# Will this change to a Trainium2 kernel pass its check?

The kernel runs 3 model parts in a row (jina, sd15, granite350) on the 8 cores of one Trainium2 chip. It is written with Tile and Bass and kept as a source tree under src/, which a build step joins into one file. The check builds it, runs it in the instruction-level simulator with the race detector on, and compares the outputs with a reference. The source before the change passes.

## The change

~~~diff
--- a/src/jina/qkv.py
+++ b/src/jina/qkv.py
@@ -4,10 +4,7 @@
 ACT, ALU = mybir.ActivationFunctionType, mybir.AluOpType
 def project(k):
     t, ps, c = k.jina, k.ps, k.const
-    used = (
-        *t.x, t.x_t, t.wk, t.wq, t.wc, t.k_ab, t.kq_c, *t.q, c.eye, c.ones, c.raw[0], c.vec[0], c.slope_row,
-        ps.P0, ps.P1, ps.b4, ps.b5, ps.b7,
-    )
+    used = (*t.x, t.x_t, t.wk, t.wq, t.k_ab, *t.q[:2], c.eye, c.ones, c.raw[0], c.vec[0], c.slope_row, ps.P0, ps.b4, ps.b5, ps.b7)
     with Section(k, "j_qkv", *used) as s:
         left = _turn(k, s, 0, None)
         for i in range(6):
@@ -18,27 +15,29 @@
                 k.pe.wait_ge(s.ACT, turned[0])
                 k.pe.wait_ge(s.DVE, turned[1])
             at = slice(128 * i, 128 * i + 128)
-            for bank, w in ((ps.P0, t.wk), (ps.P1, t.wc)):
-                last = mm.acc(k, bank[:, at], ((w[:, f, :], t.x_t[:, f, at]) for f in range(6)))
-            n = s.pe(last)
-            if i == 1:
+            n = s.pe(mm.acc(k, ps.P0[:, at], ((t.wk[:, f, :], t.x_t[:, f, at]) for f in range(6))))
+            if i == 3:
                 _columns(k, s)
-            if i == 3:
                 _leave(k, s, n, 0, 512)
         mine = bass.ds(k.pe_parity * 384, 384)
         q = s.pe(mm.acc(k, ps.b4[:, 0:384], ((t.wq[:, f, :], t.x_t[:, f, mine]) for f in range(6))))
-        a = _leave(k, s, n, 512, 768)
-        bias = lambda i, rows: vectors.column(k, "jina_b_q", i)[rows]
+        _leave(k, s, n, 512, 768)
         k.dve.wait_ge(s.PE, q)
         for h, rows in enumerate((slice(0, 64), slice(64, 128))):
-            s.dve(k.dve.tensor_scalar(out=t.q[h][rows, :], in0=ps.b4[rows, 0:384], scalar1=bias(0, rows), scalar2=0.125, op0=ALU.add, op1=ALU.mult))
-        k.act.wait_ge(s.ACT, a)
-        s.act(k.act.activation(out=t.q[2][0:64, :], in_=ps.P1[64:128, 0:768], func=ACT.Identity, bias=c.vec[0][0:64, 6:7], scale=0.125))
-def values(k):
-    t, ps = k.jina, k.ps
-    banks = (ps.b6, ps.b7, ps.b5)
-    with Section(k, "j_values", t.x_t, t.wv, t.v, *banks) as s:
-        for i, bank in enumerate(banks):
+            bias = vectors.column(k, "jina_b_q", 0)[rows]
+            s.dve(k.dve.tensor_scalar(out=t.q[h][rows, :], in0=ps.b4[rows, 0:384], scalar1=bias, scalar2=0.125, op0=ALU.add, op1=ALU.mult))
+def third(k):
+    t, ps, vec = k.jina, k.ps, k.const.vec[0]
+    with Section(k, "j_third", t.x_t, t.wc, t.wv, t.kq_c, t.q[2], t.v, vec, ps.b4, ps.b5, ps.b6, ps.b7) as s:
+        for bank, a, b in ((ps.b6, 0, 512), (ps.b7, 512, 768)):
+            n = s.pe(mm.acc(k, bank[:, 0 : b - a], ((t.wc[:, f, :], t.x_t[:, f, a:b]) for f in range(6))))
+            k.act.wait_ge(s.PE, n)
+            s.act(k.act.activation(out=t.kq_c[:, a:b], in_=bank[:, 0 : b - a], func=ACT.Identity, bias=vectors.column(k, "jina_b_k", 1)))
+            q = dict(in_=bank[64:128, 0 : b - a], func=ACT.Identity, bias=vec[0:64, 6:7], scale=0.125)
+            left = s.act(k.act.activation(out=t.q[2][0:64, a:b], **q))
+        for i, bank in enumerate((ps.b4, ps.b5, ps.b6)):
+            if i == 2:
+                k.pe.wait_ge(s.ACT, left)
             for j in range(2):
                 block = slice(128 * (2 * i + j), 128 * (2 * i + j) + 128)
                 last = mm.acc(k, bank[:, 192 * j : 192 * j + 192], ((t.x_t[:, f, block], t.wv[:, f, :]) for f in range(6)))
@@ -74,9 +73,7 @@
             d = s.dve(k.dve.tensor_copy(out=t.x_t[:, 4:6, at], in_=src))
     return a, d
 def _leave(k, s, n, lo, hi):
-    t, ps = k.jina, k.ps
+    t = k.jina
     k.dve.wait_ge(s.PE, n)
-    s.dve(k.dve.tensor_scalar(out=t.k_ab[:, lo:hi], in0=ps.P0[:, lo:hi], scalar1=vectors.column(k, "jina_b_k", 0), scalar2=None, op0=ALU.add))
-    k.act.wait_ge(s.PE, n)
-    return s.act(k.act.activation(out=t.kq_c[:, lo:hi], in_=ps.P1[:, lo:hi], func=ACT.Identity, bias=vectors.column(k, "jina_b_k", 1)))
+    s.dve(k.dve.tensor_scalar(out=t.k_ab[:, lo:hi], in0=k.ps.P0[:, lo:hi], scalar1=vectors.column(k, "jina_b_k", 0), scalar2=None, op0=ALU.add))
 
--- a/src/schedule.py
+++ b/src/schedule.py
@@ -61,7 +61,6 @@
     s_load.cross(k, None)
     j_qkv.project(k)
     j_attend.biases(k)
-    vectors.make(k, 1, ps.b7)
 def _keys(k):
     next(k.keys)
 def _drip(k, n):
@@ -80,7 +79,7 @@
         if n >= 2:
             j_attend.leave(k, u[n - 2])
         if n == 0:
-            j_qkv.values(k)
+            j_qkv.third(k)
         if n == 7:
             g_load.past_keys(k, 0, token.drop(k))
         if 1 <= n < 10:
@@ -95,6 +94,7 @@
     crit, rest = t.crit, t.rest
     k.keys = g_keys.drip(k)
     _attention(k)
+    vectors.make(k, 1, ps.b6)
     j_mixer.own_rows(k)
     j_mixer.project(k, crit)
     _norm(k, j_mixer.job(k, crit, "a"), lambda: warm(k, ps.P1, 3, 512))
@@ -184,12 +184,11 @@
     norm.rms(k, g_project.job(k, "m"))
     exchange.gather(k, every, t.h[:].rearrange(FLAT))
     norm.finish(k, j_mixer.job(k, rest, "m"))
+    rows_out.turn(k, rest.y_t, rest.y, 6, 64, ps.P0)
+    rows_out.send(k, "j_rest", rest.y, 64, 768, k.outs[0][256:768, :])
     ffn.table(k, ffn.TANH)
-    warm(k, ps.b7, 3)
     ffn.whole(k, g_feed.net(k), (ps.P1, ps.b6, ps.b7), ((ps.b6[:], 0), (ps.b7[:], 0)))
     exchange.scatter(k, sums, every)
-    rows_out.turn(k, rest.y_t, rest.y, 6, 64, ps.P0)
-    rows_out.send(k, "j_rest", rest.y, 64, 768, k.outs[0][256:768, :])
     g_feed.total(k)
     rows_out.turn(k, t.y_t, t.y, 8, 16, ps.P1)
     rows_out.send(k, "g", t.y, 16, 1024, k.outs[2][:, :], parity=False, stream=None)
~~~

## Review

The diff splits j_qkv.project, adds third with banks b4 to b7, and moves vectors.make and two rows_out calls. From the first hunk, in lines 1-80 of src/jina/qkv.py: which waits and bank writers stand around project, values and _leave before the change?

~~~text
$ cat -n src/jina/qkv.py | sed -n '1,80p'
1	from concourse import bass, mybir
2	from src.common import mm, vectors
3	from src.common.section import Section
4	ACT, ALU = mybir.ActivationFunctionType, mybir.AluOpType
5	def project(k):
6	    t, ps, c = k.jina, k.ps, k.const
7	    used = (
8	        *t.x, t.x_t, t.wk, t.wq, t.wc, t.k_ab, t.kq_c, *t.q, c.eye, c.ones, c.raw[0], c.vec[0], c.slope_row,
9	        ps.P0, ps.P1, ps.b4, ps.b5, ps.b7,
10	    )
11	    with Section(k, "j_qkv", *used) as s:
12	        left = _turn(k, s, 0, None)
13	        for i in range(6):
14	            turned = left
15	            if i < 5:
16	                left = _turn(k, s, i + 1, turned)
17	            else:
18	                k.pe.wait_ge(s.ACT, turned[0])
19	                k.pe.wait_ge(s.DVE, turned[1])
20	            at = slice(128 * i, 128 * i + 128)
21	            for bank, w in ((ps.P0, t.wk), (ps.P1, t.wc)):
22	                last = mm.acc(k, bank[:, at], ((w[:, f, :], t.x_t[:, f, at]) for f in range(6)))
23	            n = s.pe(last)
24	            if i == 1:
25	                _columns(k, s)
26	            if i == 3:
27	                _leave(k, s, n, 0, 512)
28	        mine = bass.ds(k.pe_parity * 384, 384)
29	        q = s.pe(mm.acc(k, ps.b4[:, 0:384], ((t.wq[:, f, :], t.x_t[:, f, mine]) for f in range(6))))
30	        a = _leave(k, s, n, 512, 768)
31	        bias = lambda i, rows: vectors.column(k, "jina_b_q", i)[rows]
32	        k.dve.wait_ge(s.PE, q)
33	        for h, rows in enumerate((slice(0, 64), slice(64, 128))):
34	            s.dve(k.dve.tensor_scalar(out=t.q[h][rows, :], in0=ps.b4[rows, 0:384], scalar1=bias(0, rows), scalar2=0.125, op0=ALU.add, op1=ALU.mult))
35	        k.act.wait_ge(s.ACT, a)
36	        s.act(k.act.activation(out=t.q[2][0:64, :], in_=ps.P1[64:128, 0:768], func=ACT.Identity, bias=c.vec[0][0:64, 6:7], scale=0.125))
37	def values(k):
38	    t, ps = k.jina, k.ps
39	    banks = (ps.b6, ps.b7, ps.b5)
40	    with Section(k, "j_values", t.x_t, t.wv, t.v, *banks) as s:
41	        for i, bank in enumerate(banks):
42	            for j in range(2):
43	                block = slice(128 * (2 * i + j), 128 * (2 * i + j) + 128)
44	                last = mm.acc(k, bank[:, 192 * j : 192 * j + 192], ((t.x_t[:, f, block], t.wv[:, f, :]) for f in range(6)))
45	            n = s.pe(last)
46	            k.act.wait_ge(s.PE, n)
47	            s.act(k.act.copy(out=t.v[:, 384 * i : 384 * i + 384], in_=bank[:, 0:384]))
48	def _columns(k, s):
49	    c, bank, slope = k.const, k.ps.b7, k.jina.slope
50	    mm.turn(k, bank[:, 0:8], c.raw[0][:], c.eye[:, 0:8])
51	    n = s.pe(k.pe.matmul(bank[:, 8:11], lhsT=c.ones[0:1, :], rhs=c.slope_row[:], start=True, stop=True))
52	    k.dve.wait_ge(s.PE, n)
53	    s.dve(k.dve.tensor_copy(out=c.vec[0][:, 0:6], in_=bank[:, 0:6]))
54	    s.dve(k.dve.tensor_scalar(out=c.vec[0][:, 6:8], in0=bank[:, 1:3], scalar1=0.125, scalar2=None, op0=ALU.mult))
55	    d = s.dve(k.dve.tensor_scalar(out=slope[:], in0=bank[:, 8:11], scalar1=-1.0, scalar2=None, op0=ALU.mult))
56	    s.out(s.DVE, d, slope)
57	    k.pe.wait_ge(s.DVE, d)
58	def _turn(k, s, i, left):
59	    t, ps = k.jina, k.ps
60	    if left:
61	        k.pe.wait_ge(s.ACT, left[0])
62	        k.pe.wait_ge(s.DVE, left[1])
63	    at = slice(128 * i, 128 * i + 128)
64	    for bank, first, count in ((ps.b4, 0, 4), (ps.b5, 4, 2)):
65	        for f in range(count):
66	            last = mm.turn(k, bank[:, 128 * f : 128 * f + 128], t.x[i][:, 128 * (first + f) : 128 * (first + f) + 128], k.const.eye[:])
67	        n = s.pe(last)
68	        src = bank[:, 0 : 128 * count].rearrange("p (f r) -> p f r", f=count)
69	        if first == 0:
70	            k.act.wait_ge(s.PE, n)
71	            a = s.act(k.act.copy(out=t.x_t[:, 0:4, at], in_=src))
72	        else:
73	            k.dve.wait_ge(s.PE, n)
74	            d = s.dve(k.dve.tensor_copy(out=t.x_t[:, 4:6, at], in_=src))
75	    return a, d
76	def _leave(k, s, n, lo, hi):
77	    t, ps = k.jina, k.ps
78	    k.dve.wait_ge(s.PE, n)
79	    s.dve(k.dve.tensor_scalar(out=t.k_ab[:, lo:hi], in0=ps.P0[:, lo:hi], scalar1=vectors.column(k, "jina_b_k", 0), scalar2=None, op0=ALU.add))
80	    k.act.wait_ge(s.PE, n)
~~~

Before the change, _columns ran at i == 1 (lines 24-25), and _leave at i == 3 waited on a PE count issued after line 57's PE wait. The diff puts _columns at i == 3 after n is taken, so one hazard is line 79 reading vec[0] just written on DVE at 53. Others: bank b6 and b7 sharing, the moved vectors.make, the moved rows_out. Where is Section defined and what does it order?

~~~text
$ grep -rnE '.*' src/common/section.py
1:class Section:
2:    def __init__(self, k, name, *used):
3:        self.used, self.ended, self.done, self.total = used, [], {}, {}
4:        self.PE, self.ACT, self.DVE, self.POOL = k.sems
5:        self._body = k.tc.tile_critical(name=name, done=self.done)
6:    def __enter__(self):
7:        self._body.__enter__()
8:        return self
9:    def __exit__(self, kind, *rest):
10:        if kind is None:
11:            for sem, n in self.total.items():
12:                self.done.setdefault((sem, n), []).extend(t[:] for t in self.used)
13:        return self._body.__exit__(kind, *rest)
14:    def out(self, sem, count, *tensors):
15:        self.done.setdefault((sem, count), []).extend(t[:] for t in tensors)
16:    def _count(self, sem, inst):
17:        inst.then_inc(sem, 1)
18:        self.total[sem] = self.total.get(sem, 0) + 1
19:        return self.total[sem]
20:    def pe(self, inst):
21:        return self._count(self.PE, inst)
22:    def act(self, inst):
23:        return self._count(self.ACT, inst)
24:    def dve(self, inst):
25:        return self._count(self.DVE, inst)
26:    def pool(self, inst):
27:        return self._count(self.POOL, inst)
~~~

Section opens a tile_critical with a done dict (line 5) and lists its tiles there at semaphore counts (lines 12 and 15); its counting methods (lines 16-27) add increments and no wait, so DVE to DVE order is sought in the explicit waits. Following the DVE write at src/jina/qkv.py:53 and the DVE read at 79: do the docs say whether two instructions of one engine are ordered in memory without a semaphore wait?

~~~text
$ grep -rnE '[Ss]ame[- ]engine|same queue|pipelin|program order|in-order|in order' docs
(library or docs, not printed)
~~~

The reading of Section left open whether one engine orders its own writes and reads. From line 79 of src/jina/qkv.py, which takes vectors.column as scalar1: which tile and column does vectors.column return, and where does vectors.make put its bank and waits?

~~~text
$ grep -rnE '.*' src/common/vectors.py
1:from src.common import mm
2:from src.common.section import Section
3:REPEATED = ("granite350_cos", "granite350_sin")
4:def table(*tiles):
5:    rows = {}
6:    for tile, layer in enumerate(tiles):
7:        at = 0
8:        for name, widths in layer:
9:            rows[name] = (tile, at, widths)
10:            at += len(widths)
11:        assert at <= 128, at
12:    return rows
13:def load(k, names, queue):
14:    loads = []
15:    for name in names:
16:        tile, at, widths = k.vec_rows[name]
17:        raw, src, done = k.const.raw[tile], k.ins[name], 0
18:        if name in REPEATED:
19:            loads.append((raw, raw[at : at + 1, :].rearrange("a (i w) -> a i w", w=32), src[:, :].unsqueeze(1).to_broadcast([1, 4, 32])))
20:        elif len(set(widths)) == 1:
21:            loads.append((raw, raw[at : at + len(widths), 0 : widths[0]], src[:].rearrange("(a w) -> a w", w=widths[0])))
22:        else:
23:            for i, w in enumerate(widths):
24:                loads.append((raw, raw[at + i : at + i + 1, 0:w], src[done : done + w].unsqueeze(0)))
25:                done += w
26:    k.stream.load("load_vectors", loads, queue)
27:def make(k, tile, bank):
28:    c = k.const
29:    with Section(k, "vectors", c.raw[tile], c.eye, c.vec[tile], bank) as s:
30:        cols = c.vec[tile].shape[1]
31:        n = s.pe(mm.turn(k, bank[:, 0:cols], c.raw[tile][:], c.eye[:, 0:cols]))
32:        k.act.wait_ge(s.PE, n)
33:        s.act(k.act.copy(out=c.vec[tile][:], in_=bank[:, 0:cols]))
34:def tile_of(k, name):
35:    return k.const.vec[k.vec_rows[name][0]]
36:def column(k, name, i=0, rows=128):
37:    tile, at, _ = k.vec_rows[name]
38:    return k.const.vec[tile][0:rows, at + i : at + i + 1]
39:def columns(k, name, count, n):
40:    tile, at, _ = k.vec_rows[name]
(41 lines in all)
~~~

column returns a slice of vec[tile] by vec_rows (vectors.py:36-38). The docs search pointed to docs/trainium-docs/engines/02-vector-engine.md lines 313-325, which say the gap after a DVE instruction does not make a read after write safe. What ordering does that page require between a DVE write and a scalar operand read by a later DVE instruction?

~~~text
$ cat -n docs/trainium-docs/engines/02-vector-engine.md | sed -n '312,332p'
(library or docs, not printed)
~~~

vectors.make writes vec[tile] through ACT at vectors.py:33; vec_rows stays undefined in the lines seen. From the names jina_b_k, jina_b_q and vec_rows in qkv.py and vectors.py: where is vec_rows set, and which lines read vec tile 1 or the slope?

~~~text
$ grep -rnE 'jina_b_k|jina_b_q|vec_rows|vectors\.make|raw\[|vec\[|vectors\.table|\.slope\b|j_qkv\.' src
src/schedule.py:31:    k.vec_rows = vectors.table(jina.HEAD_VECTORS, jina.VECTORS, sd15.VECTORS + granite.VECTORS)
src/schedule.py:62:    j_qkv.project(k)
src/schedule.py:64:    vectors.make(k, 1, ps.b7)
src/schedule.py:83:            j_qkv.values(k)
src/schedule.py:113:    vectors.make(k, 2, ps.b4)
src/common/vectors.py:16:        tile, at, widths = k.vec_rows[name]
src/common/vectors.py:17:        raw, src, done = k.const.raw[tile], k.ins[name], 0
src/common/vectors.py:19:            loads.append((raw, raw[at : at + 1, :].rearrange("a (i w) -> a i w", w=32), src[:, :].unsqueeze(1).to_broadcast([1, 4, 32])))
src/common/vectors.py:21:            loads.append((raw, raw[at : at + len(widths), 0 : widths[0]], src[:].rearrange("(a w) -> a w", w=widths[0])))
src/common/vectors.py:24:                loads.append((raw, raw[at + i : at + i + 1, 0:w], src[done : done + w].unsqueeze(0)))
src/common/vectors.py:29:    with Section(k, "vectors", c.raw[tile], c.eye, c.vec[tile], bank) as s:
src/common/vectors.py:30:        cols = c.vec[tile].shape[1]
src/common/vectors.py:31:        n = s.pe(mm.turn(k, bank[:, 0:cols], c.raw[tile][:], c.eye[:, 0:cols]))
src/common/vectors.py:33:        s.act(k.act.copy(out=c.vec[tile][:], in_=bank[:, 0:cols]))
src/common/vectors.py:35:    return k.const.vec[k.vec_rows[name][0]]
src/common/vectors.py:37:    tile, at, _ = k.vec_rows[name]
src/common/vectors.py:38:    return k.const.vec[tile][0:rows, at + i : at + i + 1]
src/common/vectors.py:40:    tile, at, _ = k.vec_rows[name]
src/common/vectors.py:41:    return k.const.vec[tile][:, at : at + count].unsqueeze(2).to_broadcast([128, count, n])
src/jina/plan.py:25:    t.slope = r.place("j_slope", [128, 3], F32)
src/jina/mixer.py:11:    with Section(k, "j_own", t.xo, t.xo_t, bank, eye, k.const.vec[1]) as s:
src/jina/mixer.py:49:    with Section(k, "j_bias_down", p.x1, k.const.vec[1]) as s:
src/jina/attend.py:15:    with Section(k, "j_bias", t.gap, t.slope) as s:
src/jina/attend.py:17:            n = s.pool(k.pool.tensor_scalar(out=t.bias[c][:], in0=gap, scalar1=t.slope[:, c : c + 1], scalar2=None, op0=ALU.mult))
src/jina/attend.py:71:    with Section(k, "j_mix", t.v, bank, *([k.const.vec[0], p.mix] if u.c else [])) as s:
src/jina/qkv.py:8:        *t.x, t.x_t, t.wk, t.wq, t.wc, t.k_ab, t.kq_c, *t.q, c.eye, c.ones, c.raw[0], c.vec[0], c.slope_row,
src/jina/qkv.py:31:        bias = lambda i, rows: vectors.column(k, "jina_b_q", i)[rows]
src/jina/qkv.py:36:        s.act(k.act.activation(out=t.q[2][0:64, :], in_=ps.P1[64:128, 0:768], func=ACT.Identity, bias=c.vec[0][0:64, 6:7], scale=0.125))
src/jina/qkv.py:49:    c, bank, slope = k.const, k.ps.b7, k.jina.slope
src/jina/qkv.py:50:    mm.turn(k, bank[:, 0:8], c.raw[0][:], c.eye[:, 0:8])
src/jina/qkv.py:53:    s.dve(k.dve.tensor_copy(out=c.vec[0][:, 0:6], in_=bank[:, 0:6]))
src/jina/qkv.py:54:    s.dve(k.dve.tensor_scalar(out=c.vec[0][:, 6:8], in0=bank[:, 1:3], scalar1=0.125, scalar2=None, op0=ALU.mult))
src/jina/qkv.py:79:    s.dve(k.dve.tensor_scalar(out=t.k_ab[:, lo:hi], in0=ps.P0[:, lo:hi], scalar1=vectors.column(k, "jina_b_k", 0), scalar2=None, op0=ALU.add))
src/jina/qkv.py:81:    return s.act(k.act.activation(out=t.kq_c[:, lo:hi], in_=ps.P1[:, lo:hi], func=ACT.Identity, bias=vectors.column(k, "jina_b_k", 1)))
src/sd15/cross.py:24:    with Section(k, "s_bias", t.x, k.const.vec[2]) as s:
src/sd15/own.py:16:    with Section(k, "s_residual", y0, t.x, k.const.vec[2]) as s:
src/granite/keys.py:33:    with Section(k, "g_rotation", t.rot, t.shift, t.q2, c.eye, c.vec[2]) as s:
~~~

The vector page says the gap gives no visibility, though in the cases it measured one intervening DVE instruction was enough; lines 54 and 55 of qkv.py stand between 53 and 79. vec_rows is set at schedule.py:31; no printed line gives the columns yet. The page points on to a section from line 331: does it say what two unheld Vector instructions may overlap on?

~~~text
$ cat -n docs/trainium-docs/engines/02-vector-engine.md | sed -n '331,360p'
(library or docs, not printed)
~~~

The printed lines do not show how the simulator's race detector treats one engine's own instructions, which decides line 53 against line 79. From the words race detector and the same-engine rule on the vector page: where in lib/concourse is the detector described, and does it order instructions by engine or by semaphore?

~~~text
$ grep -rnE '[Rr]ace.?[Dd]etect|[Ss]ame.engine|relaxed.order|strict.order|detect_race|happens.before' lib/concourse
(library or docs, not printed)
~~~

That section covers held and hanging instructions, not the visibility of a write; the lib search pointed to race_detector.pyi, a stub whose class RaceDetector starts at line 112, without its rule shown. From the phrase race detector on the vector page: do the docs state whether it accepts a same-engine read after write that intervening instructions alone separate?

~~~text
$ grep -rnE 'race detector.*(engine|wait|order)|(read[- ]after[- ]write|RAW|stale).*(engine|semaphore|wait|op)' docs
(library or docs, not printed)
~~~

The search pointed to 04-gpsimd-engine.md lines 142-145, where the detector is said to report an unwaited pair of a narrower kind: a Pool instruction reading partitions that another Q7 core wrote in the Pool instruction just before. To settle line 53 against line 79 the bytes must overlap. From jina.HEAD_VECTORS at schedule.py:31: which rows do jina_b_k and jina_b_q take, and is column jina_b_k 0 within 0:6?

~~~text
$ grep -rnE 'VECTORS\b|"jina_b_|"jina_.*\(128|b_k|b_q' src/jina
src/jina/config.py:6:    **{f"jina_b_{x}": (HEADS4,) for x in "qkv"},
src/jina/config.py:9:    **{f"jina_b_{x}": (ALL,) for x in ("gate", "up")},
src/jina/config.py:12:HEAD_VECTORS = [(f"jina_b_{x}", (128, 64)) for x in "qkv"]
src/jina/config.py:13:VECTORS = [
src/jina/config.py:14:    *((f"jina_{x}", (128,) * 6) for x in ("b_o", "g_a", "b_a", "b_down", "g_m", "b_m")),
src/jina/config.py:15:    *((f"jina_b_{x}", (128,) * 3) for x in ("gate", "up")),
src/jina/mixer.py:22:                out=t.xo_t[:, tiles], in0=bank[:, 0:288].rearrange("p (m r) -> p m r", m=3), in1=vectors.columns(k, "jina_b_o", TILES, 96)[:, tiles], op=ALU.add
src/jina/mixer.py:46:        gain=f"jina_g_{x}", bias=f"jina_b_{x}", eps=EPS, outs=outs,
src/jina/mixer.py:50:        s.dve(k.dve.tensor_tensor(out=p.x1[:], in0=p.x1[:], in1=vectors.columns(k, "jina_b_down", TILES, p.part.rows), op=ALU.add))
src/jina/attend.py:84:            s.act(k.act.activation(out=dst[rows, :, to : to + half], in_=src, func=ACT.Identity, bias=vectors.column(k, "jina_b_v", chunk)[rows]))
src/jina/qkv.py:31:        bias = lambda i, rows: vectors.column(k, "jina_b_q", i)[rows]
src/jina/qkv.py:79:    s.dve(k.dve.tensor_scalar(out=t.k_ab[:, lo:hi], in0=ps.P0[:, lo:hi], scalar1=vectors.column(k, "jina_b_k", 0), scalar2=None, op0=ALU.add))
src/jina/qkv.py:81:    return s.act(k.act.activation(out=t.kq_c[:, lo:hi], in_=ps.P1[:, lo:hi], func=ACT.Identity, bias=vectors.column(k, "jina_b_k", 1)))
~~~

config.py:12 and vectors.py:6-10 place jina_b_q in columns 0-1 and jina_b_k in 2-3, so line 79 reads column 2, which line 53 writes. The new order lets line 79's wait name a PE count from before _columns. Following the detector question to the programming pages: does one engine's issue order, or an intervening instruction, satisfy it?

~~~text
$ grep -rnE 'detector|[Ss]ame[- ]engine|own semaphore|own earlier|intervening' docs/trainium-docs/programming-models
(library or docs, not printed)
~~~

The programming pages point to 01-bass.md line 203, which calls same-engine waits often required; the lines found gave no detector rule for intervening instructions. The earlier search named 04-gpsimd-engine.md lines 142-145 for the unwaited pair. Does that passage tie the detector's report to waits alone, which decides line 53 against line 79?

~~~text
$ cat -n docs/trainium-docs/engines/04-gpsimd-engine.md | sed -n '132,150p'
(library or docs, not printed)
~~~

The passage ties the detector's report to a missing wait, though for Pool; its rule for DVE was not printed. Column 2 of vec[0] is written at qkv.py:53 and read at 79; between them only PE waits on a DVE count (line 57), DVE does not. Open: the q[2] order against attention, banks b4 to b7 in third, and the later vectors.make and rows_out. Does the run report that pair?

## Verdict

1. The change moves _columns from i == 1 to i == 3, directly before _leave(k, s, n, 0, 512), after n is taken. It also splits off third and moves vectors.make and rows_out.
2. config.py:12 with vectors.py:6-10 puts jina_b_k 0 in column 2 of vec[0]. qkv.py:53 writes columns 0-5 on DVE; line 79 reads column 2 on DVE as a scalar.
3. Before: line 57 made PE wait for DVE count d at i == 1. PE then issued the matmuls of i == 2 and i == 3, and line 78 waited for that later count n, so the write was complete before the read.
4. Now: n precedes _columns on PE, so line 78 is no longer behind line 57. Line 52 waits on PE before the write, not after it. Lines 54-55 only stand between. Section's counting methods (section.py:16-27) add increments, no wait.
5. The second _leave takes n of i == 5, issued after line 57, so it stays ordered.
6. 02-vector-engine.md:325 asks raw Bass for a semaphore on such a dependency, though in the cases it measured on hardware one intervening DVE instruction was enough. The detector likely counts waits alone; its DVE rule was not read.
7. Open, weighed lower: q[2] before attention's use, banks in third, the moved vectors.make and rows_out.
8. The risk at 53 against 79 weighs most: a data race.

Forecast: data race.

## The check

~~~text
tile_stack_jina_sd15_granite350.py: 36 modules, 1520 lines
E   concourse.bass_interp.WorkerRaceCondition: Worker process crashed during simulation: 1 (exit code 1), 2 (exit code 1), 3 (exit code 1), 4 (exit code 1), 5 (exit code 1), 6 (exit code 1), 7 (exit code 1), 8 (exit code 1)
E   Worker 1 raised bass_rust.RaceCondition: Single-core race (core 0)
E   READ(timed_kernel/vec0_102) without proper synchronization with prior op WRITE(timed_kernel/vec0_102) which is DVE instruction #14, but this READ is only synchronized with DVE instructions through #12.
E   Prior Instruction I-537 : DVE TensorCopy wait:S[pe_count]>=15 out=[dt.float32@timed_kernel/vec0_102_set:[[8, 128], [1, 6]]] in=[dt.float32@b7_set:[[512, 128], [1, 6]]]  update:S[dve_count]++1 layer=timed_kernel
E   Current Instruction I-542 : DVE TensorScalarPtr wait:S[pe_count]>=14 out=[dt.bfloat16@timed_kernel/j_k_ab_120_set:[[768, 128], [1, 512]]] in=[dt.float32@P0_set:[[1024, 128], [1, 512]], dt.float32@timed_kernel/vec0_102_set+2:[[8, 128], [1, 1]]] op0=AluOpType.add reverse0=False op1=AluOpType.bypass reverse1=False apply_transpose=False is_tensor_scalar_addr=False is_scalar_tensor_tensor=False is_tensor_tensor_scan=False negate_second_output=False  update:S[dve_count]++1 layer=timed_kernel
E   Prior WRITE AP: PhysicalAccessPattern(ap=[[8, 128], [1, 6]], offset=0, dtype=dt.float32, dynamic_ap_info=None, memref='timed_kernel/vec0_102', memsetref='timed_kernel/vec0_102_set', shape_register=None, bass_ap=None)
E   Current READ AP: PhysicalAccessPattern(ap=[[8, 128], [1, 1]], offset=2, dtype=dt.float32, dynamic_ap_info=None, memref='timed_kernel/vec0_102', memsetref='timed_kernel/vec0_102_set', shape_register=None, bass_ap=None)
E   Shadow view of prior WRITE:134
E   Shadow view of current READ:152
E   Prior Instruction Traceback:
E     File "test_sim_stack_jina_sd15_granite350.py", line 1161, in test_tile_stack_jina_sd15_granite350
E       _rtest()
E     File "test_sim_stack_jina_sd15_granite350.py", line 867, in test_tile_stack_jina_sd15_granite350
E       _ret = tile_stack_jina_sd15_granite350_kernel(tc, ins, outs)
E     File "src/main.py:8, in tile_stack_jina_sd15_granite350_kernel
E       schedule__run(tc, ins, outs)
E     File "src/schedule.py:33, in schedule__run
E       schedule___begin(k)
E     File "src/schedule.py:62, in schedule___begin
E       jina_qkv__project(k)
E     File "src/jina/qkv.py:20, in jina_qkv__project
E       jina_qkv___columns(k, s)
E     File "src/jina/qkv.py:52, in jina_qkv___columns
E       s.dve(k.dve.tensor_copy(out=c.vec[0][:, 0:6], in_=bank[:, 0:6]))
E   Current Instruction Traceback:
E     File "test_sim_stack_jina_sd15_granite350.py", line 1161, in test_tile_stack_jina_sd15_granite350
E       _rtest()
E     File "test_sim_stack_jina_sd15_granite350.py", line 867, in test_tile_stack_jina_sd15_granite350
E       _ret = tile_stack_jina_sd15_granite350_kernel(tc, ins, outs)
E     File "src/main.py:8, in tile_stack_jina_sd15_granite350_kernel
E       schedule__run(tc, ins, outs)
E     File "src/schedule.py:33, in schedule__run
E       schedule___begin(k)
E     File "src/schedule.py:62, in schedule___begin
E       jina_qkv__project(k)
E     File "src/jina/qkv.py:21, in jina_qkv__project
E       jina_qkv___leave(k, s, n, 0, 512)
E     File "src/jina/qkv.py:78, in jina_qkv___leave
E       s.dve(k.dve.tensor_scalar(out=t.k_ab[:, lo:hi], in0=k.ps.P0[:, lo:hi], scalar1=common_vectors__column(k, "jina_b_k", 0), scalar2=None, op0=jina_qkv__ALU.add))
E   caused by RuntimeError: in instruction I-542: OpDebugInfo(OpDebugInfoData { op_name: None, tensorizer_id: None, filename: Some("tile_stack_jina_sd15_granite350.py"), lineno: Some(1036), bass_funcname: Some("jina_qkv___leave"), kernel_name: Some("test_tile_stack_jina_sd15_granite350:timed_kernel"), 
E   (The other workers' errors are in this exception's `raised`, and on stderr.)
1 failed
~~~

## Finding the cause

The run reported the pair asked about: DVE write of vec0 columns 0-5 against the read at offset 2, the read holding pe_count 14 and the write 15. From the first hunk: how do the changed loop, _columns and _leave stand in src/jina/qkv.py now, and which lines would take the missing wait?

~~~text
$ cat -n src/jina/qkv.py | sed -n '5,64p'
5	def project(k):
6	    t, ps, c = k.jina, k.ps, k.const
7	    used = (*t.x, t.x_t, t.wk, t.wq, t.k_ab, *t.q[:2], c.eye, c.ones, c.raw[0], c.vec[0], c.slope_row, ps.P0, ps.b4, ps.b5, ps.b7)
8	    with Section(k, "j_qkv", *used) as s:
9	        left = _turn(k, s, 0, None)
10	        for i in range(6):
11	            turned = left
12	            if i < 5:
13	                left = _turn(k, s, i + 1, turned)
14	            else:
15	                k.pe.wait_ge(s.ACT, turned[0])
16	                k.pe.wait_ge(s.DVE, turned[1])
17	            at = slice(128 * i, 128 * i + 128)
18	            n = s.pe(mm.acc(k, ps.P0[:, at], ((t.wk[:, f, :], t.x_t[:, f, at]) for f in range(6))))
19	            if i == 3:
20	                _columns(k, s)
21	                _leave(k, s, n, 0, 512)
22	        mine = bass.ds(k.pe_parity * 384, 384)
23	        q = s.pe(mm.acc(k, ps.b4[:, 0:384], ((t.wq[:, f, :], t.x_t[:, f, mine]) for f in range(6))))
24	        _leave(k, s, n, 512, 768)
25	        k.dve.wait_ge(s.PE, q)
26	        for h, rows in enumerate((slice(0, 64), slice(64, 128))):
27	            bias = vectors.column(k, "jina_b_q", 0)[rows]
28	            s.dve(k.dve.tensor_scalar(out=t.q[h][rows, :], in0=ps.b4[rows, 0:384], scalar1=bias, scalar2=0.125, op0=ALU.add, op1=ALU.mult))
29	def third(k):
30	    t, ps, vec = k.jina, k.ps, k.const.vec[0]
31	    with Section(k, "j_third", t.x_t, t.wc, t.wv, t.kq_c, t.q[2], t.v, vec, ps.b4, ps.b5, ps.b6, ps.b7) as s:
32	        for bank, a, b in ((ps.b6, 0, 512), (ps.b7, 512, 768)):
33	            n = s.pe(mm.acc(k, bank[:, 0 : b - a], ((t.wc[:, f, :], t.x_t[:, f, a:b]) for f in range(6))))
34	            k.act.wait_ge(s.PE, n)
35	            s.act(k.act.activation(out=t.kq_c[:, a:b], in_=bank[:, 0 : b - a], func=ACT.Identity, bias=vectors.column(k, "jina_b_k", 1)))
36	            q = dict(in_=bank[64:128, 0 : b - a], func=ACT.Identity, bias=vec[0:64, 6:7], scale=0.125)
37	            left = s.act(k.act.activation(out=t.q[2][0:64, a:b], **q))
38	        for i, bank in enumerate((ps.b4, ps.b5, ps.b6)):
39	            if i == 2:
40	                k.pe.wait_ge(s.ACT, left)
41	            for j in range(2):
42	                block = slice(128 * (2 * i + j), 128 * (2 * i + j) + 128)
43	                last = mm.acc(k, bank[:, 192 * j : 192 * j + 192], ((t.x_t[:, f, block], t.wv[:, f, :]) for f in range(6)))
44	            n = s.pe(last)
45	            k.act.wait_ge(s.PE, n)
46	            s.act(k.act.copy(out=t.v[:, 384 * i : 384 * i + 384], in_=bank[:, 0:384]))
47	def _columns(k, s):
48	    c, bank, slope = k.const, k.ps.b7, k.jina.slope
49	    mm.turn(k, bank[:, 0:8], c.raw[0][:], c.eye[:, 0:8])
50	    n = s.pe(k.pe.matmul(bank[:, 8:11], lhsT=c.ones[0:1, :], rhs=c.slope_row[:], start=True, stop=True))
51	    k.dve.wait_ge(s.PE, n)
52	    s.dve(k.dve.tensor_copy(out=c.vec[0][:, 0:6], in_=bank[:, 0:6]))
53	    s.dve(k.dve.tensor_scalar(out=c.vec[0][:, 6:8], in0=bank[:, 1:3], scalar1=0.125, scalar2=None, op0=ALU.mult))
54	    d = s.dve(k.dve.tensor_scalar(out=slope[:], in0=bank[:, 8:11], scalar1=-1.0, scalar2=None, op0=ALU.mult))
55	    s.out(s.DVE, d, slope)
56	    k.pe.wait_ge(s.DVE, d)
57	def _turn(k, s, i, left):
58	    t, ps = k.jina, k.ps
59	    if left:
60	        k.pe.wait_ge(s.ACT, left[0])
61	        k.pe.wait_ge(s.DVE, left[1])
62	    at = slice(128 * i, 128 * i + 128)
63	    for bank, first, count in ((ps.b4, 0, 4), (ps.b5, 4, 2)):
64	        for f in range(count):
~~~

Lines 19-21 call _leave straight after _columns with n from line 18, and line 54 gives d, which line 56 makes PE wait for but DVE does not. The next open point is q[2] and kq_c, written by third at lines 35-37. From the schedule hunk: when does third run against the attention units?

~~~text
$ cat -n src/schedule.py | sed -n '36,100p'
36	        _granite(k)
37	def _norm(k, job, gap):
38	    norm.center(k, job)
39	    gap()
40	    norm.finish(k, job)
41	def _begin(k):
42	    name = lambda layer: [n for n, _ in layer]
43	    t, ps = k.jina, k.ps
44	    consts.make(k)
45	    j_attend.gaps(k)
46	    j_load.keys(k)
47	    j_load.positions(k)
48	    vectors.load(k, name(jina.HEAD_VECTORS), "sp")
49	    j_load.others(k)
50	    ffn.table(k, ffn.LOGS)
51	    k.pe_parity, k.pool_parity = (e.snap(e.partition_id() & 1) for e in (k.pe, k.pool))
52	    for view in (t.q[0][64:128], t.q[1][0:64], t.q[2][64:128], t.v[:, 1152:1216], t.wo_c[64:128], k.sd15.wcq[:, :, 640:688], t.crit.mix[:], t.rest.mix[:]):
53	        k.pool.memset(view, 0.0)
54	    vectors.load(k, name(jina.VECTORS), "sp")
55	    k.pid = k.sp.partition_id()
56	    j_load.own(k)
57	    s_load.memory(k)
58	    s_load.own(k, None)
59	    vectors.load(k, name(sd15.VECTORS + granite.VECTORS), "sp")
60	    g_keys.shift_table(k)
61	    s_load.cross(k, None)
62	    j_qkv.project(k)
63	    j_attend.biases(k)
64	def _keys(k):
65	    next(k.keys)
66	def _drip(k, n):
67	    for _ in range(n):
68	        next(k.drip, None)
69	def _attention(k):
70	    crit, rest = k.jina.crit, k.jina.rest
71	    u = j_attend.units(crit, 0) + j_attend.units(rest, 3)
72	    pair = (k.ps.P0, k.ps.P1)
73	    j_attend.scores(k, u[0], pair[0])
74	    for n in range(11):
75	        if n < 8:
76	            j_attend.scores(k, u[n + 1], pair[(n + 1) % 2])
77	        if n < 9:
78	            j_attend.weigh(k, u[n], pair[n % 2])
79	        if n >= 2:
80	            j_attend.leave(k, u[n - 2])
81	        if n == 0:
82	            j_qkv.third(k)
83	        if n == 7:
84	            g_load.past_keys(k, 0, token.drop(k))
85	        if 1 <= n < 10:
86	            j_attend.invert(k, u[n - 1])
87	            j_attend.turn(k, u[n - 1])
88	        if n >= 2:
89	            j_attend.mix(k, u[n - 2])
90	        if n == 4:
91	            exchange.scatter(k, crit.mix_in[:], crit.mix[:])
92	def _jina(k):
93	    t, ps = k.jina, k.ps
94	    crit, rest = t.crit, t.rest
95	    k.keys = g_keys.drip(k)
96	    _attention(k)
97	    vectors.make(k, 1, ps.b6)
98	    j_mixer.own_rows(k)
99	    j_mixer.project(k, crit)
100	    _norm(k, j_mixer.job(k, crit, "a"), lambda: warm(k, ps.P1, 3, 512))
~~~

Scores run on u[0] and u[1] before third (lines 73-82), and u[2] is scored at n == 1, after third. Whether u[0] and u[1] read q[2] or kq_c is not shown. From j_attend.units and scores in these lines: which q and key tiles, and which banks, does each unit use?

~~~text
$ cat -n src/jina/attend.py | sed -n '1,75p'
1	from types import SimpleNamespace
2	from concourse import bass, mybir
3	from src.common import mm, vectors
4	from src.common.section import Section
5	ACT, ALU = mybir.ActivationFunctionType, mybir.AluOpType
6	def gaps(k):
7	    gap = k.jina.gap
8	    with Section(k, "j_gaps", gap) as s:
9	        n = s.pool(k.pool.iota(gap[:], [[1, 3], [2, 640]], base=-513, channel_multiplier=-2, allow_small_or_imprecise_dtypes=True))
10	        k.dve.wait_ge(s.POOL, n)
11	        s.dve(k.dve.scalar_tensor_tensor(out=gap[:], in0=gap[:], scalar=-1.0, in1=gap[:], op0=ALU.mult, op1=ALU.max))
12	def biases(k):
13	    t = k.jina
14	    gap = t.gap[:, bass.ds(1 - k.pool_parity, 2), :]
15	    with Section(k, "j_bias", t.gap, t.slope) as s:
16	        for c in range(3):
17	            n = s.pool(k.pool.tensor_scalar(out=t.bias[c][:], in0=gap, scalar1=t.slope[:, c : c + 1], scalar2=None, op0=ALU.mult))
18	            s.out(s.POOL, n, t.bias[c])
19	def window(slot):
20	    return slice(256 - 128 * slot, 640 - 128 * slot)
21	def units(p, first):
22	    return [
23	        SimpleNamespace(p=p, i=i, slot=slot, c=c, b=(first + 3 * i + c) % 3, d=(first + 3 * i + c) % 2)
24	        for i, slot in enumerate(p.part.slots) for c in range(3)
25	    ]
26	def scores(k, u, bank):
27	    t = k.jina
28	    q, key = t.q[u.c], t.kq_c if u.c == 2 else t.k_ab
29	    cols = bass.ds(k.pe_parity * 384 + 128 * u.slot, 128) if u.c == 2 else slice(128 * u.slot, 128 * u.slot + 128)
30	    with Section(k, "j_scores", q, key, bank) as s:
31	        for lo, hi in ((0, 512), (512, 768)):
32	            last = k.pe.matmul(bank[:, lo:hi], lhsT=q[:, cols], rhs=key[:, lo:hi], start=True, stop=True)
33	        s.pe(last)
34	def weigh(k, u, bank):
35	    t, b = k.jina, u.b
36	    both = lambda ap: ap.rearrange("p (a j) -> p a j", a=2)
37	    with Section(k, "j_weigh", t.bias[u.c], t.s[b], t.low[b]) as s:
38	        d = s.dve(k.dve.tensor_tensor_reduce(
39	            out=both(t.s[b][:]), in0=both(bank[:, 0:768]), in1=t.bias[u.c][:, :, window(u.slot)],
40	            scale=-1.0, scalar=3.0e38, op0=ALU.add, op1=ALU.min, accum_out=t.low[b][:],
41	        ))
42	        s.out(s.DVE, d, bank)
43	        k.act.wait_ge(s.DVE, d)
44	        a = s.act(k.act.activation(out=t.p[b][:], in_=t.s[b][:], func=ACT.Exp, bias=t.low[b][:], scale=-1.0, accum_out=t.sum[b][:]))
45	        s.out(s.ACT, a, t.p[b], t.sum[b])
46	def invert(k, u):
47	    t, b, diag = k.jina, u.b, k.jina.diag[u.d]
48	    with Section(k, "j_invert", t.sum[b], t.inv[b], diag, k.const.eye) as s:
49	        d = s.dve(k.dve.reciprocal(out=t.inv[b][:], in_=t.sum[b][:]))
50	        k.dve.wait_ge(s.DVE, d)
51	        s.dve(k.dve.tensor_scalar(out=diag[:], in0=k.const.eye[:], scalar1=t.inv[b][:], scalar2=None, op0=ALU.mult))
52	def turn(k, u):
53	    t, b, b4, b5, pt, diag = k.jina, u.b, k.ps.b4, k.ps.b5, k.jina.pt[u.d][0], k.jina.diag[u.d]
54	    with Section(k, "j_turn", pt, b4) as s:
55	        at = lambda j: slice(128 * j, 128 * j + 128)
56	        for j in range(4):
57	            last = mm.turn(k, b4[:, at(j)], t.p[b][:, at(j)], diag[:])
58	        n = s.pe(last)
59	        k.act.wait_ge(s.PE, n)
60	        s.act(k.act.copy(out=pt[:], in_=b4[:]))
61	        for j in range(2):
62	            last = mm.turn(k, b5[:, at(j)], t.p[b][:, at(4 + j)], diag[:])
63	        s.out(s.PE, s.pe(last), t.p[b], diag, b5)
64	def leave(k, u):
65	    pt, b5 = k.jina.pt[u.d][1], k.ps.b5
66	    with Section(k, "j_leave", pt, b5) as s:
67	        s.dve(k.dve.tensor_copy(out=pt[:], in_=b5[:, 0:256]))
68	def mix(k, u):
69	    t, p, pt, half = k.jina, u.p, k.jina.pt[u.d], u.p.part.half
70	    bank, at, first = ((k.ps.b7, 0, 0), (k.ps.b7, 128, 0), (k.ps.b6, 0, 128))[u.c]
71	    with Section(k, "j_mix", t.v, bank, *([k.const.vec[0], p.mix] if u.c else [])) as s:
72	        v = lambda j: t.v[:, 192 * j + first : 192 * j + first + 128]
73	        turned = [pt[j // 4][:, 128 * (j % 4) : 128 * (j % 4) + 128] for j in range(6)]
74	        n = s.pe(mm.acc(k, bank[:, at : at + 128], ((v(j), turned[j]) for j in range(6))))
75	        s.out(s.PE, n, *pt)
~~~

attend.py:28-29 gives q[2] and kq_c to c == 2 alone; units (21-25) count c from 0, so u[0] and u[1] use neither, and u[2] follows third. The rows_out move stays open. From its names in the schedule hunk: which tiles, banks and queue do turn and send hold?

~~~text
$ grep -rnE '.*' src/common/rows_out.py
1:from concourse import mybir
2:from src.common import exchange, mm
3:from src.common.section import Section
4:def turn(k, y_t, y, tiles, rows, bank):
5:    with Section(k, "rows", y_t, y, bank, k.const.eye) as s:
6:        for m in range(tiles):
7:            last = mm.turn(k, bank[0:rows, 128 * m : 128 * m + 128], y_t[:, m, :], k.const.eye[:])
8:        n = s.pe(last)
9:        k.act.wait_ge(s.PE, n)
10:        s.act(k.act.copy(out=y[:, 0:512], in_=bank[0:rows, 0:512]))
11:        k.dve.wait_ge(s.PE, n)
12:        s.dve(k.dve.tensor_copy(out=y[:, 512 : 128 * tiles], in_=bank[0:rows, 512 : 128 * tiles]))
13:def send(k, name, y, rows, d, dst, parity=True, stream="side"):
14:    all_rows = k.nc.dram_tensor(f"{name}_rows", [8, rows, d], mybir.dt.bfloat16)
15:    exchange.gather_rows(k, all_rows[:, :, :], y[:, 0:d], stream)
16:    if not parity:
17:        k.sp.dma_start(out=dst, in_=all_rows[:, :, :].rearrange("r i f -> (r i) f"))
18:        return
19:    for odd in range(2):
20:        src = all_rows[:, :, :].rearrange("r (two i) f -> two r i f", two=2)[odd]
21:        k.sp.dma_start(out=dst.rearrange("(r i two) f -> two r i f", r=8, two=2)[odd], in_=src)
~~~

rows_out.turn declares y_t, y, bank and eye to its section and waits on PE for both copies (lines 5-12); send uses the stream argument. These lines show no queue depth or where P0 is used again, so the move stays open for the run. Does a DVE wait on d in _columns clear the reported pair and let the rest pass?

The message names a DVE read of vec0 at offset 2 (I-542, line 78, in _leave) against the DVE write of columns 0-5 (I-537, line 52, in _columns). The write waits for pe_count 15, the read for pe_count 14. The detector counts the read as synchronized with DVE instructions through #12, while the write is #14. The change moved _columns from i == 1 to i == 3, between the taking of n at line 18 and _leave at line 21. Before, n came from matmuls that PE issued after its wait on d (line 56), so waiting for n covered the write. Now n predates the write, and the two DVE instructions at lines 53-54 between them do not count as a wait. The moved call set it off.

~~~diff
--- a/src/jina/qkv.py
+++ b/src/jina/qkv.py
@@ -54,6 +54,7 @@
     d = s.dve(k.dve.tensor_scalar(out=slope[:], in0=bank[:, 8:11], scalar1=-1.0, scalar2=None, op0=ALU.mult))
     s.out(s.DVE, d, slope)
     k.pe.wait_ge(s.DVE, d)
+    k.dve.wait_ge(s.DVE, d)
 def _turn(k, s, i, left):
     t, ps = k.jina, k.ps
     if left:
~~~

With the DVE wait on d ahead of the first _leave, the read at offset 2 follows the completed write, so the vec0 report should go away. The kernel likely passes; one remaining doubt is the earlier rows_out pair in the Granite part, whose later use of P0 was not read.

~~~text
tile_stack_jina_sd15_granite350.py: 36 modules, 1521 lines
Relative error of output 0 in the simulator: 3.979e-03
Relative error of output 1 in the simulator: 7.113e-03
Relative error of output 2 in the simulator: 7.384e-03
1 passed
~~~

## Why

In src/jina/qkv.py the change moved _columns from i == 1 to i == 3, between the taking of n in that pass and the first _leave. _columns writes columns 0-5 of vec[0] on DVE, and that _leave reads column 2 on DVE after waiting for n. The run raised RaceCondition on this pair: the write waits for pe_count 15, the read for 14; the write is DVE instruction #14, while the read is synchronized with DVE through #12. With k.dve.wait_ge(s.DVE, d) added at the end of _columns, and nothing else, the check passed. In these versions this read held where its PE count was issued after PE's wait on d, or where DVE itself waited for d, and failed where that count came before _columns and DVE had no wait on d.

Read before the verdict: src/jina/qkv.py:1-80, docs/trainium-docs/engines/02-vector-engine.md:312-332, docs/trainium-docs/engines/02-vector-engine.md:331-360, docs/trainium-docs/engines/04-gpsimd-engine.md:132-150.
